# Will this change to a Trainium2 kernel pass its check?

The kernel runs 3 model parts in a row (mamba780, stable3, mt5d) on the 8 cores of one Trainium2 chip. It is written with Tile and Bass and kept as a source tree under src/, which a build step joins into one file. The check builds it, runs it in the instruction-level simulator with the race detector on, and compares the outputs with a reference. The source before the change passes.

## The change

~~~diff
--- a/src/schedule.py
+++ b/src/schedule.py
@@ -33,7 +33,7 @@
         s_load.cache(g, s.k, ins["stable3_k_past"], range(1))
         s_vectors = g.stream.vectors("s_vectors", nc.sync, s_load.vectors(s, ins))
         s_load.cache(g, s.k, ins["stable3_k_past"], range(1, 12))
-        s_load.projections(g, s, ins)
+        s_load.projections(g, s, ins, range(0, 3))
         switch(g, LOG_EXP)
         at.ready = consts.build(g)
         at.cleared = links.clear(g, m)
@@ -62,6 +62,10 @@
         switch(g, LOG_EXP)
     x.deal(m.every[:].bitcast(INT32), m.mine[:].bitcast(INT32), "R p S c -> S p R c")
     with g.section("turn a"):
+        s_load.head_weights(g, s, ins, at.pid)
+        s_load.rest_weights(g, s, ins, at.pid)
+        for names, tiles in ((("w_q", "w_k", "w_v"), (t.wq, t.wk, t.wv)), (("w_ck", "w_cv", "w_cq"), (t.wck, t.wcv, t.wcq))):
+            t_load.heads(g, ins, at.pid, names, tiles)
         turns.turn("ADADADADADADADAD")
     with g.section("mamba out"):
         finish.finish(g, m, at)
@@ -75,16 +79,15 @@
         own = s_load.residual(g, s, m.y0, nc.gpsimd.partition_id())
         s_norm.stats(g, s, at, m.y0)
         warm(g, 2, 14, m.y0)
+        nc.sync.wait_ge(g.dve.sem, at.arrived)
+        weights = s_load.projections(g, s, ins, range(3, 5))
         s_norm.norm(g, s, at, m.y0)
-        warm(g, 2, 4)
-        project.project(g, s, at)
+        warm(g, 2, 6)
+        project.project(g, s, at, weights)
         v_loads = s_load.cache(g, s.v, ins["stable3_v_past"], range(8))
         nc.sync.wait_ge(*own)
         nc.sync.wait_ge(g.pe.sem, at.h_read)
         v_loads += s_load.cache(g, s.v, ins["stable3_v_past"], range(8, 12))
-        s_load.head_weights(g, s, ins, at.pid)
-        t_load.heads(g, ins, at.pid, ("w_q", "w_k", "w_v"), (t.wq, t.wk, t.wv))
-        s_load.rest_weights(g, s, ins, at.pid)
         values.clear(g, s, at)
         project.turn(g, s, at)
         project.product(g, s, at)
@@ -107,10 +110,10 @@
         softmax.weights(g, s, at, 2)
         nc.sync.wait_ge(g.pe.sem, at.scored)
         t_load.rows(g, ins, "mem", t.mem)
-        t_load.heads(g, ins, at.pid, ("w_ck", "w_cv", "w_cq"), (t.wck, t.wcv, t.wcq))
-        for n in range(sc.THIRDS):
-            values.values(g, s, at, v_loads, n)
+        values.values(g, s, at, v_loads, 0)
+        values.values(g, s, at, v_loads, 1)
         values.new_weights(g, s, at)
+        values.values(g, s, at, v_loads, 2)
         values.finish(g, s, at)
     x.gather(s.every[:, :32 * sc.B].rearrange("p (r h b) -> p r h b", r=8, h=sc.HEADS), s.mix[:], "R p h b -> S p R h b")
     src = source.Source(g, t)
@@ -156,11 +159,10 @@
         cross_attention.mix(g, t, at)
         out.add(g, s.y_rest, s.x_rest, 2, mid, done)
     x.gather(every2, t.cmix[:], "R p t -> S p R t")
+    with g.section("clock b"):
+        warm(g, 7, 13)
     with g.section("cross out"):
-        done = out.multiply(g, s, s.wo_rest, 7, tail)
         halves = add_out.add_out(g, t, at, t.every2, t.wco, t.x1, t.x2)
-        out.add(g, s.y_rest, s.x_rest, 7, tail, done)
-    x.gather(t.rests[:], s.y_rest[:], "R p c -> S p R c")
     with g.section("forward"):
         g.stream.vectors("t_own", nc.sync, [(t.x2_own, t.x2_own[:], t.x2[:, bass.ds(at.pid * 96, 96)])], t.x2)
         t_norm.norm(g, t, at, t.x2, 2)
@@ -171,12 +173,15 @@
         forward.parts(g, t, at)
     x.deal(t.every3[:], t.parts[:], "R p S c -> S p R c")
     nc.sync.dma_start(out=by_core(outs[1][:, :768]), in_=t.x[:])
+    with g.section("last"):
+        done = out.multiply(g, s, s.wo_rest, 7, tail)
+        forward.finish(g, t)
+        out.add(g, s.y_rest, s.x_rest, 7, tail, done)
+    x.gather(t.last[:], t.y[:], "R p c -> S p R c")
+    x.gather(t.rests[:], s.y_rest[:], "R p c -> S p R c")
+    nc.sync.dma_start(out=by_core(outs[2][:, :]), in_=t.last[:])
     nc.sync.dma_start(out=by_core(outs[1][:, 768:1536]), in_=t.rests[:, :, :sc.MID_OUT])
     nc.sync.dma_start(out=by_core(outs[1][:, 1536:]), in_=t.rests[:, :, sc.MID_OUT:])
-    with g.section("last"):
-        forward.finish(g, t)
-    x.gather(t.last[:], t.y[:], "R p c -> S p R c")
-    nc.sync.dma_start(out=by_core(outs[2][:, :]), in_=t.last[:])
 def run(g, m, s, t, x, ins, outs):
     at = SimpleNamespace(pb={}, st={}, diag={}, powers={}, qb={})
     m.g_o = g.vectors.add(ins["mamba780_g_o"])
--- a/src/stable3/load.py
+++ b/src/stable3/load.py
@@ -8,11 +8,14 @@
         for s in range(2):
             loads.append((p.turn, p.turn[:, i, c.ROT * s:c.ROT * (s + 1)], get(name)[0:1, :].to_broadcast([c.B, c.ROT])))
     return loads
-def projections(g, p, ins):
-    for i, tile in enumerate(p.w):
+def projections(g, p, ins, groups):
+    tickets = {}
+    for i in groups:
+        tile, tickets[i] = p.w[i], []
         for j, name in enumerate(("w_q", "w_k", "w_v")):
             rows = ins["stable3_" + name].rearrange("(p k) c -> p k c", k=c.KT)[:, c.GROUP * i:c.GROUP * (i + 1), :]
-            g.stream.load(tile, tile[:, j], rows)
+            tickets[i].append(g.stream.load(tile, tile[:, j], rows))
+    return tickets
 def cache(g, tiles, source, loads=range(2 * c.PAIRS // c.IN_TILE)):
     tickets = []
     for first in (c.IN_LOAD * i for i in loads):
--- a/src/stable3/norm.py
+++ b/src/stable3/norm.py
@@ -27,24 +27,25 @@
     nc.scalar.wait_ge(act.sem, log)
     at.rstd = act.up(nc.scalar.activation(p.rstd[:], p.log[:], Act.Exp, scale=-0.5))
     g.finished(y0, p.sums, p.weights, p.mean, p.h, p.sq, p.var, p.mean2, p.log, p.rstd, k.eps6)
+PARTS = ((0, "D", range(0, 5)), (1, "A", range(5, 10)), (5, "D", range(10, 15)), (7, "A", range(15, 18)), (6, "D", range(18, c.KT)))
 def norm(g, p, at, y0):
-    nc, k, pe, act, dve, pool = g.nc, g.consts, g.pe, g.act, g.dve, g.pool
+    nc, k, pe, act, dve = g.nc, g.consts, g.pe, g.act, g.dve
     x = y0[:].rearrange("p r c -> p (r c)")
     nc.vector.wait_ge(act.sem, at.rstd)
     for out, cols in ((slice(0, c.INNER), slice(0, c.INNER)), (slice(c.INNER, c.D), slice(0, c.REPEAT))):
         at.h = dve.up(nc.vector.tensor_scalar(p.h[:, out], x[:, cols], p.mean[:], p.rstd[:], Alu.add, Alu.mult))
     nc.tensor.wait_ge(dve.sem, at.h)
-    for bank, tiles in ((0, range(0, 6)), (1, range(6, 14)), (5, range(14, c.KT))):
-        ps = g.arena.bank(bank, BF16)
+    for bank, letter, tiles in PARTS:
+        ps = g.arena.bank(bank)
         for i, kt in enumerate(tiles):
-            turned = nc.tensor.transpose(ps[:, 128 * i:128 * i + 128], p.h[:, kt::c.KT], k.ident[:])
+            turned = nc.tensor.matmul(ps[:, c.B * i:c.B * i + c.B], p.h[:, kt::c.KT], k.ident[:, 32:], start=True, stop=True)
         at.h_read = pe.up(turned)
-        (nc.scalar if bank == 1 else nc.vector).wait_ge(pe.sem, at.h_read)
+        (nc.scalar if letter == "A" else nc.vector).wait_ge(pe.sem, at.h_read)
         for i, kt in enumerate(tiles):
-            src, gain, bias = ps[:, 128 * i + 32:128 * i + 128], p.gain[:, 0, kt:kt + 1], p.gain[:, 1, kt:kt + 1]
-            if bank == 1:
+            src, gain, bias = ps[:, c.B * i:c.B * i + c.B], p.gain[:, 0, kt:kt + 1], p.gain[:, 1, kt:kt + 1]
+            if letter == "A":
                 at.ht_act = act.up(nc.scalar.activation(p.ht[:, kt, :], src, Act.Identity, scale=gain, bias=bias))
             else:
                 at.ht_dve = dve.up(nc.vector.tensor_scalar(p.ht[:, kt, :], src, gain, bias, Alu.mult, Alu.add))
-    g.finished(y0, p.mean, p.h, p.rstd, p.gain, p.ht, k.ident, g.arena.pairs[0], g.arena.pairs[2])
+    g.finished(y0, p.mean, p.h, p.rstd, p.gain, p.ht, k.ident, g.arena.pairs[0], g.arena.pairs[2], g.arena.pairs[3])
 
--- a/src/stable3/project.py
+++ b/src/stable3/project.py
@@ -1,11 +1,14 @@
 from concourse import mybir
 from src.stable3 import config as c
 Act, Alu, Axis = mybir.ActivationFunctionType, mybir.AluOpType, mybir.AxisListType
-def project(g, p, at):
+def project(g, p, at, tickets):
     nc, pe, act, dve = g.nc, g.pe, g.act, g.dve
     nc.tensor.wait_ge(dve.sem, at.ht_dve)
     nc.tensor.wait_ge(act.sem, at.ht_act)
     for kt in range(c.KT):
+        if kt % c.GROUP == 0:
+            for ticket in tickets.get(kt // c.GROUP, ()):
+                nc.tensor.wait_ge(*ticket)
         tile = p.w[kt // c.GROUP]
         for i in range(3):
             last = nc.tensor.matmul(g.arena.bank(2 + i)[:c.B, :c.OWN], p.ht[:, kt, :], tile[:, i, kt % c.GROUP, :],
~~~

## Review

The diff moves weight loads in src/schedule.py from after the norm to "turn a", splits s_load.projections into ranges 0-3 and 3-5, and adds a wait on at.arrived. Which sections, queues and earlier instructions surround those hunks in src/schedule.py?

~~~text
$ cat -n src/schedule.py | sed -n '14,93p'
14	from src.stable3 import keys, masks, out, project, queries, scores, softmax, values
15	from src.stable3 import load as s_load
16	from src.stable3 import norm as s_norm
17	Engine = mybir.EngineType
18	ORDERED = {Engine.PE, Engine.Activation, Engine.DVE, Engine.Pool}
19	INT32 = mybir.dt.int32
20	def by_core(columns):
21	    return columns.rearrange("t (r c) -> t r c", r=8)
22	def mamba(g, m, s, t, at, x, ins, outs, turns):
23	    nc = g.nc
24	    with g.section("mamba in"):
25	        at.x = g.stream.vectors("m_x", nc.scalar, [(m.x, m.x[:], ins["mamba780_x"][:, :])])
26	        at.early = g.stream.vectors("m_early", nc.scalar, m_load.early(m, ins))
27	        at.rows = g.stream.vectors("rows", nc.scalar, g.vectors.loads)
28	        at.pid = nc.sync.partition_id()
29	        at.late = g.stream.vectors("m_late", nc.sync, m_load.late(m, ins, at.pid))
30	        at.w_pair = g.stream.vectors("m_pair", nc.sync, m_load.pair(m, ins))
31	        m_load.gate(g, m, ins, at)
32	        m_load.weights(g, m, ins, at, at.pid)
33	        s_load.cache(g, s.k, ins["stable3_k_past"], range(1))
34	        s_vectors = g.stream.vectors("s_vectors", nc.sync, s_load.vectors(s, ins))
35	        s_load.cache(g, s.k, ins["stable3_k_past"], range(1, 12))
36	        s_load.projections(g, s, ins)
37	        switch(g, LOG_EXP)
38	        at.ready = consts.build(g)
39	        at.cleared = links.clear(g, m)
40	        queries.clear(g, s)
41	        masks.masks(g, s, at)
42	        s_norm.constants(g, s, s_vectors)
43	        conv.diagonals(g, m, at, range(3, 5), at.early, 7)
44	        m_norm.norm(g, m, at)
45	        decay.steps(g, m, at)
46	        warm(g, 5, 4)
47	        switch(g, EXP_TANH)
48	        conv.diagonals(g, m, at, range(0, 3), at.late, 6)
49	        at.pair = conv.conv(g, m, at, m.w_pair, at.w_pair, (3, 2), (4, 5))
50	        decay.fade(g, m, at)
51	        at.vectors = g.vectors.turn(g, at.rows, 7)
52	        gate.gate(g, m, at)
53	        links.links(g, m, at)
54	        conv.skips(g, m, at)
55	        at.val = conv.conv(g, m, at, m.w_val, at.w_val, (0, 3), (6, 7))
56	        warm(g, 5, 5)
57	        links.weighted(g, m, at)
58	        warm(g, 5, 3)
59	        mix.mix(g, m, at)
60	        warm(g, 5, 3)
61	        mix.parts(g, m, at)
62	        switch(g, LOG_EXP)
63	    x.deal(m.every[:].bitcast(INT32), m.mine[:].bitcast(INT32), "R p S c -> S p R c")
64	    with g.section("turn a"):
65	        turns.turn("ADADADADADADADAD")
66	    with g.section("mamba out"):
67	        finish.finish(g, m, at)
68	    x.gather(m.y0[:], m.y[:], "R p c -> S p R c")
69	    nc.gpsimd.dma_start(out=by_core(outs[0][:, :]), in_=m.y0[:])
70	    with g.section("turn b"):
71	        turns.turn("ADADADADADADAD")
72	def stable(g, m, s, t, at, x, ins, outs, turns):
73	    nc = g.nc
74	    with g.section("attention"):
75	        own = s_load.residual(g, s, m.y0, nc.gpsimd.partition_id())
76	        s_norm.stats(g, s, at, m.y0)
77	        warm(g, 2, 14, m.y0)
78	        s_norm.norm(g, s, at, m.y0)
79	        warm(g, 2, 4)
80	        project.project(g, s, at)
81	        v_loads = s_load.cache(g, s.v, ins["stable3_v_past"], range(8))
82	        nc.sync.wait_ge(*own)
83	        nc.sync.wait_ge(g.pe.sem, at.h_read)
84	        v_loads += s_load.cache(g, s.v, ins["stable3_v_past"], range(8, 12))
85	        s_load.head_weights(g, s, ins, at.pid)
86	        t_load.heads(g, ins, at.pid, ("w_q", "w_k", "w_v"), (t.wq, t.wk, t.wv))
87	        s_load.rest_weights(g, s, ins, at.pid)
88	        values.clear(g, s, at)
89	        project.turn(g, s, at)
90	        project.product(g, s, at)
91	        queries.queries(g, s, at)
92	        scores.scores(g, s, at, 0)
93	        scored = [at.scored]
~~~

Lines 75 to 87 show the old order: weights issued after the norm; hazards to decide are overlap of s.w, head, rest and t weights with live tiles, the at.arrived count, sync-queue blocking, banks 5, 6 and 7, and reordered values. Where in src is at.arrived set, and where do these weights and stream tickets live?

~~~text
$ grep -rnE 'arrived|def (load|vectors|bank|finished|head_weights|rest_weights|heads|turn|place|warm)\b|\b(wq|wck|wcv|wo_rest|w_rest|rests|last|y_rest|x_rest|ht)\b *=|tile\(' src
src/stable3/norm.py:14:    sums = at.arrived = dve.up(nc.vector.tensor_reduce(p.sums[:], x.rearrange("p (i c) -> p i c", i=3), Axis.X, Alu.add))
src/stable3/queries.py:20:                last = nc.tensor.transpose(ps[:, first:first + c.B], p.q[:, h, c.PAD + d:c.PAD + d + 128], k.ident[:c.B, :c.B])
src/stable3/values.py:35:            last = nc.tensor.matmul(mix[:cols, 2 * pair:2 * pair + 2, :], tile[:, first:first + cols], p.pb[:, n, s, i, :],
src/stable3/values.py:44:        last = nc.tensor.matmul(mix[:, h, :], p.v_new[:, c.HEAD * h:c.HEAD * h + c.HEAD], p.new_diag[:, h, :], start=False, stop=h == 3, skip_group_check=True)
src/stable3/project.py:11:            last = nc.tensor.matmul(g.arena.bank(2 + i)[:c.B, :c.OWN], p.ht[:, kt, :], tile[:, i, kt % c.GROUP, :],
src/stable3/project.py:15:def turn(g, p, at):
src/stable3/scores.py:16:            last = nc.tensor.matmul(banks[:, col:col + 8 * count], tile[:, chunk:chunk + 128], p.qb[:, done:done + count, :, 2 * pair:2 * pair + 2],
src/stable3/load.py:3:def vectors(p, ins):
src/stable3/load.py:23:def head_weights(g, p, ins, pid):
src/stable3/load.py:26:def rest_weights(g, p, ins, pid):
src/stable3/out.py:7:        last = g.nc.tensor.matmul(ps, p.every[:, c.B * i:c.B * i + 128], weights[:, i, cols], start=i == 0, stop=i == 31)
src/stable3/keys.py:7:    def turn(self, engines, warm_bank=None):
src/stable3/keys.py:21:                last = nc.tensor.transpose(ps[:, 128 * i:128 * i + 128], flat[:, 128 * i:128 * i + 128], g.consts.ident[:])
src/mamba780/mix.py:13:            last = nc.tensor.matmul(ps[:, m, :], p.vd[:, 2 * m + e, :], p.link[:, 2 * m + e, :], start=False, stop=e == 1)
src/mamba780/mix.py:29:            last = nc.tensor.matmul(ps, p.mg[:, m, :], p.w_o[:, m, 2 * c.OUT * i:2 * c.OUT * (i + 1)], start=m == 0, stop=m == c.TILES - 1)
src/mamba780/mix.py:37:        last = nc.tensor.matmul(ps, p.m2[:, m, :], k.ones[:], start=m == 0, stop=m == c.TILES - 1)
src/mamba780/decay.py:9:        last = nc.tensor.matmul(ps, p.xt[:, kt, :], p.w_dt[:, kt, :], start=kt == 0, stop=kt == c.KT - 1)
src/mamba780/links.py:27:        last = nc.tensor.transpose(ps[:, 128 * m:128 * m + 128], p.ut[:, m, :], k.ident[:])
src/mamba780/gate.py:11:            last = nc.tensor.matmul(ps[:, m, :], p.w_z[:, kt, 128 * m:128 * m + 128], p.xt[:, kt, :], start=kt == 0, stop=kt == c.KT - 1)
src/mamba780/conv.py:11:        last = nc.tensor.transpose(tp[:, c.TAPS * m:c.TAPS * m + c.TAPS], p.taps[:, 128 * m:128 * m + 128], k.ident[:c.TAPS, :c.TAPS])
src/mamba780/conv.py:40:            last = nc.tensor.matmul(ps[:, m, :], weights[:, kt, 128 * m:128 * m + 128], p.xt[:, kt, :], start=kt == 0, stop=kt == c.KT - 1)
src/mamba780/conv.py:51:            last = nc.tensor.matmul(ps[:, m - first, :], p.tap_diag[:, m, j, :], p.wide[:, m, j:j + 128], start=j == 0, stop=j == c.TAPS - 1)
src/mamba780/finish.py:8:    sq = at.arrived = dve.up(nc.vector.tensor_reduce(p.sq[:], p.every[:, :, c.OUT:].bitcast(F32).rearrange("p r c -> p (r c)"), Axis.X, Alu.add))
src/mamba780/finish.py:14:        last = nc.tensor.matmul(ps, k.ident[:], p.every[:, r, :c.OUT], start=r == 0, stop=r == 7)
src/common/clock.py:3:def warm(g, bank, count, behind=None):
src/common/section.py:15:    def finished(self, *tensors):
src/common/arena.py:29:    def bank(self, i, dtype=F32):
src/common/stream.py:10:    def load(self, tensor, out, source):
src/common/stream.py:23:    def vectors(self, name, engine, loads, *sources):
src/common/vectors.py:14:    def turn(self, g, ticket, bank):
src/mt5d/norm.py:21:            last = nc.tensor.transpose(ps[:, c.T * i:c.T * i + c.T], flat[:, 128 * kt:128 * kt + 128], k.ident[:c.T, :c.T])
src/mt5d/norm.py:45:        last = nc.tensor.matmul(ps, weights[:, kt, :], p.xt[:, kt, :], start=kt == 0, stop=kt == c.KT - 1)
src/mt5d/add_out.py:15:            last = nc.tensor.matmul(ps, every[:, c.T * r:c.T * r + c.T], weights[:, r, cols], start=False, stop=r == 7)
src/mt5d/source.py:6:    def turn(self, engines):
src/mt5d/source.py:15:                last = nc.tensor.transpose(ps[:, 128 * m:128 * m + 128], p.mem[:, m, 128 * kt:128 * kt + 128], g.consts.ident[:])
src/mt5d/source.py:28:            last = nc.tensor.matmul(ps, p.wck[:, kt, :], p.mt[:, kt, cols], start=kt == 0, stop=kt == c.KT - 1)
src/mt5d/source.py:39:                last = nc.tensor.matmul(ps[:, m, :], p.mt[:, kt, 128 * m:128 * m + 128], p.wcv[:, kt, :], start=kt == 0, stop=kt == c.KT - 1)
src/mt5d/own_attention.py:12:        last = nc.tensor.matmul(ps, p.xt[:, kt, :], p.wv[:, kt, :], start=kt == 0, stop=kt == c.KT - 1)
src/mt5d/own_attention.py:29:        last = nc.tensor.matmul(ps[:, i, :], p.qt[:, i, :], p.kt[:], start=False, stop=i == 1, skip_group_check=True)
src/mt5d/own_attention.py:48:        last = nc.tensor.transpose(pt[:, c.T * i:c.T * i + c.T], p.p[:, i, :], k.ident[:c.T, :c.T])
(50 lines in all)
~~~

The list shows at.arrived set at src/mamba780/finish.py:8 and again at src/stable3/norm.py:14, which runs before the new wait; stream.load is at src/common/stream.py:10, while placement was not shown. How does a stream ticket, with its semaphore and tile dependencies, get issued in lines 1 to 40?

~~~text
$ cat -n src/common/stream.py | sed -n '1,45p'
1	DEPTH = 8
2	class Stream:
3	    def __init__(self, tc):
4	        self.tc, self.nc = tc, tc.nc
5	        self.ring = [tc.alloc_semaphore(f"load{i}") for i in range(DEPTH)]
6	        self.counts, self.issued, self.done = [0] * DEPTH, 0, None
7	        self.flight = DEPTH
8	    def enter(self, done):
9	        self.counts, self.done = [0] * DEPTH, done
10	    def load(self, tensor, out, source):
11	        slot = self.issued % DEPTH
12	        sem = self.ring[slot]
13	        if self.counts[slot]:
14	            self.nc.sync.wait_ge(sem, self.counts[slot])
15	        before = (self.issued - self.flight) % DEPTH
16	        if self.flight < DEPTH and self.counts[before]:
17	            self.nc.sync.wait_ge(self.ring[before], self.counts[before])
18	        self.nc.sync.dma_start(out=out, in_=source).then_inc(sem, 16)
19	        self.issued += 1
20	        self.counts[slot] += 16
21	        self.done[(sem, self.counts[slot])] = [tensor[:]]
22	        return sem, self.counts[slot]
23	    def vectors(self, name, engine, loads, *sources):
24	        sem, count = self.tc.alloc_semaphore(name), 16 * len(loads)
25	        for _, out, source in loads:
26	            engine.dma_start(out=out, in_=source).then_inc(sem, 16)
27	        self.done[(sem, count)] = [t[:] for t in {id(t): t for t in [*sources, *(t for t, _, _ in loads)]}.values()]
28	        return sem, count
~~~

stream.py lines 8 to 22 show sync waiting for the earlier load of a ring slot, and counts reset at enter, so tickets hold only inside a section. Each section's handling of stream.enter and g.finished tensors decides tile release: what do lines 1 to 40 of src/common/section.py, named at line 15 in the list, do?

~~~text
$ cat -n src/common/section.py | sed -n '1,40p'
1	class Count:
2	    def __init__(self, tc, name):
3	        self.sem, self.n = tc.alloc_semaphore(name), 0
4	    def up(self, instruction):
5	        instruction.then_inc(self.sem, 1)
6	        self.n += 1
7	        return self.n
8	class Program:
9	    def __init__(self, tc, arena, consts, vectors, stream):
10	        self.tc, self.nc, self.arena, self.consts, self.vectors, self.stream = tc, tc.nc, arena, consts, vectors, stream
11	        self.pe, self.act, self.dve, self.pool = (Count(tc, n) for n in ("pe", "act", "dve", "pool"))
12	        self.open = None
13	    def section(self, name):
14	        return Section(self, name)
15	    def finished(self, *tensors):
16	        for count in (self.pe, self.act, self.dve, self.pool):
17	            if count.n:
18	                self.open.done.setdefault((count.sem, count.n), []).extend(t[:] for t in tensors)
19	class Section:
20	    def __init__(self, program, name):
21	        self.program, self.done = program, {}
22	        self.guard = program.tc.tile_critical(name=name, done=self.done)
23	    def __enter__(self):
24	        p = self.program
25	        for count in (p.pe, p.act, p.dve, p.pool):
26	            count.n = 0
27	        p.open = self
28	        p.stream.enter(self.done)
29	        self.guard.__enter__()
30	        return self
31	    def __exit__(self, *error):
32	        self.program.open = None
33	        return self.guard.__exit__(*error)
~~~

The next matter is memory: which lines of src place s.ht, wo_rest, the t weights, rests and last at offsets?

~~~text
$ grep -rnE 'wo_rest|wck|rests|\bht\b|\bwo_head\b|\"w\"|tile_at|offset|after=|alloc_sbuf|def plan|place' src
src/main.py:29:        inboxes = [m.every, m.y0, s.every, t.x, t.rests, t.every1, t.every2, t.every3, t.last]
src/stable3/norm.py:46:                at.ht_act = act.up(nc.scalar.activation(p.ht[:, kt, :], src, Act.Identity, scale=gain, bias=bias))
src/stable3/norm.py:48:                at.ht_dve = dve.up(nc.vector.tensor_scalar(p.ht[:, kt, :], src, gain, bias, Alu.mult, Alu.add))
src/stable3/norm.py:49:    g.finished(y0, p.mean, p.h, p.rstd, p.gain, p.ht, k.ident, g.arena.pairs[0], g.arena.pairs[2])
src/stable3/project.py:11:            last = nc.tensor.matmul(g.arena.bank(2 + i)[:c.B, :c.OWN], p.ht[:, kt, :], tile[:, i, kt % c.GROUP, :],
src/stable3/project.py:14:    g.finished(p.ht, *p.w, *g.arena.pairs[1:3])
src/stable3/plan.py:12:        take(first, "wo_head", [c.HEAD, 32, c.HEAD_OUT], BF16)
src/stable3/plan.py:13:        take(first, "wo_rest", [c.HEAD, 32, c.REST_OUT], BF16)
src/stable3/plan.py:20:            ("ht", [128, c.KT, c.B], BF16), ("q", [c.B, c.HEADS, 2 * c.PAD + c.HEAD], BF16), ("k_new", [c.B, c.HEADS, c.HEAD], BF16), ("straight", [c.B, 2, c.HEADS, 2 * c.ROT], F32), ("swap", [c.B, 2, c.HEADS, 2, c.ROT], F32), ("k_raw", [c.B, c.HEADS, c.HEAD], F32),
src/stable3/load.py:25:    g.stream.load(p.wo_head, p.wo_head[:], rows[:, :, bass.ds(pid * c.HEAD_OUT, c.HEAD_OUT)])
src/stable3/load.py:28:    g.stream.load(p.wo_rest, p.wo_rest[:, :, :c.MID_OUT], rows[:, :, bass.ds(pid * c.MID_OUT + 768, c.MID_OUT)])
src/stable3/load.py:29:    g.stream.load(p.wo_rest, p.wo_rest[:, :, c.MID_OUT:], rows[:, :, bass.ds(pid * c.TAIL_OUT + c.INNER, c.TAIL_OUT)])
src/schedule.py:110:        t_load.heads(g, ins, at.pid, ("w_ck", "w_cv", "w_cq"), (t.wck, t.wcv, t.wcq))
src/schedule.py:122:        out.add(g, s.y_head, s.x_head, 2, span, out.multiply(g, s, s.wo_head, 2, span))
src/schedule.py:154:        done = out.multiply(g, s, s.wo_rest, 2, mid)
src/schedule.py:160:        done = out.multiply(g, s, s.wo_rest, 7, tail)
src/schedule.py:163:    x.gather(t.rests[:], s.y_rest[:], "R p c -> S p R c")
src/schedule.py:174:    nc.sync.dma_start(out=by_core(outs[1][:, 768:1536]), in_=t.rests[:, :, :sc.MID_OUT])
src/schedule.py:175:    nc.sync.dma_start(out=by_core(outs[1][:, 1536:]), in_=t.rests[:, :, sc.MID_OUT:])
src/common/arena.py:17:        tensor = self.arena.nc.alloc_sbuf_tensor_at(name, list(shape), dtype, offset=self.arena.base + at)
src/mt5d/source.py:28:            last = nc.tensor.matmul(ps, p.wck[:, kt, :], p.mt[:, kt, cols], start=kt == 0, stop=kt == c.KT - 1)
src/mt5d/source.py:32:        g.finished(p.mt, p.wck, p.ckt, g.arena.pairs[0])
src/mt5d/plan.py:7:        for region, names in zip(gaps, (("wq", "wk"), ("wv", "wck", "wcv"), ("wcq",))):
src/mt5d/plan.py:15:            ("every3", [c.T, 8, c.OWN]), ("last", [c.T, 8, c.OWN]), ("rests", [c.T, 8, 224]),
src/build.py:3:The modules import each other as usual, by full path: "from src.common.arena import place", "from src.common import arena".
src/build.py:20:    return SRC.parent / (module.replace(".", "/") + ".py")
src/build.py:47:        self.prefix = "" if name == "src.main" else name.removeprefix("src.").replace(".", "_") + "__"
src/build.py:89:            self.edits.append((n.lineno, n.col_offset, n.end_col_offset, new))
src/build.py:95:                self.edit(n.lineno, n.col_offset, n.id, new)
src/build.py:103:                        self.edits.append((a.lineno, a.col_offset, a.end_col_offset, f"{a.name} as {self.prefix}{short}"))
src/build.py:105:                        self.edits.append((a.lineno, a.col_offset, a.end_col_offset, f"{a.name}, {short} as {self.prefix}{short}"))
src/build.py:108:            self.edits.append((n.lineno, n.col_offset, n.end_col_offset, "global " + ", ".join(self.prefix + x for x in n.names)))
src/build.py:112:            self.edit(n.lineno, line.index(n.name.encode(), line.index(b"class " if isinstance(n, ast.ClassDef) else b"def ", n.col_offset) + 4), n.name, self.prefix + n.name)
src/build.py:181:    def place(name):
src/build.py:186:                place(x)
src/build.py:191:            place(name)
src/build.py:195:        where.append((len(out), name.replace(".", "/") + ".py"))
~~~

src/stable3/plan.py:12-20 sets wo_head, wo_rest and ht, and section.py:15-18 records each finished tensor at the engine counts. Memory sharing decides the earlier loads and the wo_rest use moved to "last": which regions do lines 1 to 50 of that plan assign?

~~~text
$ cat -n src/stable3/plan.py | sed -n '1,50p'
1	from src.common.arena import BF16, F32
2	from src.stable3 import config as c
3	class Plan:
4	    def __init__(self, r):
5	        def take(region, name, shape, dtype):
6	            tensor = region.take("s_" + name, shape, dtype)
7	            setattr(self, name, tensor)
8	        keys, values, first, second, third = (x.again() for x in (r.keys, r.values, r.first, r.second, r.third))
9	        self.k = [keys.take(f"s_k{i}", [128, c.IN_TILE * c.ROW], BF16) for i in range(c.PAIRS // c.IN_TILE)]
10	        self.v = [values.take(f"s_v{i}", [128, c.IN_TILE * c.ROW], BF16) for i in range(c.PAIRS // c.IN_TILE)]
11	        self.w = [third.take(f"s_w{i}", [128, 3, c.GROUP, c.OWN], BF16) for i in range(c.KT // c.GROUP)]
12	        take(first, "wo_head", [c.HEAD, 32, c.HEAD_OUT], BF16)
13	        take(first, "wo_rest", [c.HEAD, 32, c.REST_OUT], BF16)
14	        take(r.values.again(49920), "h", [128, c.D], BF16)
15	        take(second, "every", [c.HEAD, 32 * c.B + 32], BF16)
16	        for name, shape, dtype in (
17	            ("gb", [128, 2, c.KT], BF16), ("gain", [128, 2, c.KT], F32), ("turn", [c.B, 2, 2 * c.ROT], BF16),
18	            ("sums", [128, 3], F32), ("weights", [128, 3], F32), ("mean", [128, 1], F32), ("sq", [128, 2], F32), ("var", [128, 1], F32), ("mean2", [128, 1], F32),
19	            ("log", [128, 1], F32), ("rstd", [128, 1], F32),
20	            ("ht", [128, c.KT, c.B], BF16), ("q", [c.B, c.HEADS, 2 * c.PAD + c.HEAD], BF16), ("k_new", [c.B, c.HEADS, c.HEAD], BF16), ("straight", [c.B, 2, c.HEADS, 2 * c.ROT], F32), ("swap", [c.B, 2, c.HEADS, 2, c.ROT], F32), ("k_raw", [c.B, c.HEADS, c.HEAD], F32),
21	            ("v_new", [c.B, c.OWN], BF16), ("s_new", [c.B, c.HEADS], F32),
22	            ("new", [128, c.THIRDS], F32), ("top", [128, c.THIRDS], F32), ("shift_by", [128, c.THIRDS], F32), ("total", [128, c.THIRDS], F32),
23	            ("p_new", [128, c.THIRDS], F32), ("inverse", [128, c.THIRDS], F32),
24	            ("by_seq", [c.B, 2, 16], F32),
25	            ("third", [c.B, c.THIRDS], F32),
26	            ("by_pair", [128, 16, 2], F32),
27	            ("by_head", [128, 2, 2], F32),
28	            ("by_side", [128, 2], F32),
29	            ("x_head", [c.B, c.HEAD_OUT], BF16), ("x_rest", [c.B, c.REST_OUT], BF16),
30	        ):
31	            take(r.rest, name, shape, dtype)
32	        work = r.third.again()
33	        for name, shape, dtype in (
34	            ("product", [c.B, c.HEADS, c.HEAD], F32), ("s_spread", [c.B, 2, 2, 16, 2], F32), ("qb", [128, 12, c.HEADS, c.B], BF16),
35	            ("mask", [128, c.LOW, 2, 16], F32), ("st", [128, c.THIRDS, c.SPAN], F32), ("e", [128, c.THIRDS, c.SPAN], BF16), ("p", [128, c.THIRDS, c.SPAN], BF16),
36	            ("pb", [128, c.THIRDS, c.LOW, c.IN_THIRD, 2 * c.HEADS], BF16), ("p_spread", [128, c.THIRDS, 32], F32),
37	            ("new_diag", [c.B, c.HEADS, c.B], BF16), ("mix", [c.HEAD, c.HEADS, c.B], BF16),
38	            ("y_head", [c.B, c.HEAD_OUT], BF16), ("y_rest", [c.B, c.REST_OUT], BF16),
39	        ):
40	            take(work, name, shape, dtype)
41	        self.spare = work
42	        self.gaps = [second, first, r.rest]
~~~

plan.py:8-13 puts s.w over third and wo_head and wo_rest over first, each restarted with again(). Tiles of the mamba stage may lie there too, since the loads now start before "mamba out" (schedule.py:66). Which mamba tiles, such as m.every and m.y0, lie in which regions of src/mamba780/plan.py?

~~~text
$ cat -n src/mamba780/plan.py | sed -n '1,50p'
1	from src.common.arena import BF16, F32
2	from src.mamba780 import config as c
3	class Plan:
4	    def __init__(self, r):
5	        self.tensors = []
6	        work = r.values.again()
7	        def take(region, name, shape, dtype):
8	            tensor = region.take("m_" + name, shape, dtype, self.tensors)
9	            setattr(self, name, tensor)
10	        first, second = r.first.again(), r.second.again()
11	        take(first, "w_pair", [128, c.KT, 256], BF16)
12	        take(first, "w_val", [128, c.KT, c.OWN], BF16)
13	        take(first, "w_z", [128, c.KT, c.OWN], BF16)
14	        take(second, "w_o", [128, c.TILES, c.D], BF16)
15	        for name, shape, dtype in (
16	            ("x", [128, c.D], BF16), ("x_own", [128, c.OUT], BF16), ("w_dt", [128, c.KT, c.HEADS], BF16),
17	            ("g_a", [128, c.KT], BF16), ("skip", [128, c.HEADS], BF16),
18	            ("dt_bias", [128, c.HEADS], BF16), ("a_log", [128, c.HEADS], BF16), ("taps", [c.TAPS, 5 * 128], BF16),
19	            ("xt", [128, c.KT, 128], BF16), ("junk", [128, c.D], BF16), ("ssq", [128, 1], F32), ("rstd", [128, 1], F32),
20	            ("log", [128, 1], F32), ("rdiag", [128, 128], F32), ("rb", [128, 128], F32),
21	            ("z", [128, c.HEADS], F32), ("z_abs", [128, c.HEADS], F32), ("z_exp", [128, c.HEADS], F32), ("z_log", [128, c.HEADS], F32),
22	            ("dt", [128, c.HEADS], F32), ("ea", [128, c.HEADS], F32), ("adt", [128, c.HEADS], F32),
23	            ("adt_up", [128, c.HEADS, 128], F32), ("fade", [128, c.HEADS, 128], BF16),
24	            ("taps_t", [128, 5 * c.TAPS], F32), ("tap_diag", [128, 5, c.TAPS, 128], BF16), ("skip_diag", [128, c.TILES, 128], BF16),
25	            ("wide", [128, 5, 3 + 128], BF16), ("tanh", [128, 5, 128], F32), ("ut", [128, 5, 128], BF16),
26	            ("gm", [128, 128], BF16), ("link", [128, c.HEADS, 128], BF16), ("vd", [128, c.HEADS, 128], BF16),
27	            ("gate", [128, c.TILES, 128], F32), ("gate_tanh", [128, c.TILES, 128], F32), ("sg", [128, c.TILES, 128], F32),
28	            ("sgo", [128, c.TILES, 128], F32), ("m", [128, c.TILES, 128], BF16), ("mg", [128, c.TILES, 128], BF16),
29	            ("m2", [128, c.TILES, 128], BF16), ("mine", [128, 8, c.PART], BF16),
30	            ("sq", [128, 1], F32), ("sq_log", [128, 1], F32), ("r2", [128, 1], F32), ("y", [128, c.OUT], BF16),
31	        ):
32	            take(work, name, shape, dtype)
33	        inbox = r.values.again(55040)
34	        take(inbox, "every", [128, 8, c.PART], BF16)
35	        take(inbox, "y0", [128, 8, c.OUT], BF16)
~~~

The mamba plan puts w_pair, w_val and w_z in first, w_o in second, and every and y0 in values at 55040. gaps of stable3/plan.py:42 continue second, first and rest. Where does src/mt5d/plan.py, whose line 7 splits the heads over gaps, put wq to wcq, every2, x, rests and last?

~~~text
$ cat -n src/mt5d/plan.py | sed -n '1,60p'
1	from src.common.arena import BF16, F32
2	from src.mt5d import config as c
3	class Plan:
4	    def __init__(self, r, spare, gaps):
5	        def take(region, name, shape, dtype):
6	            setattr(self, name, region.take("t_" + name, shape, dtype))
7	        for region, names in zip(gaps, (("wq", "wk"), ("wv", "wck", "wcv"), ("wcq",))):
8	            for name in names:
9	                take(region, name, [128, c.KT, c.OWN if name.endswith("v") else c.QK], BF16)
10	        keys, values = r.keys.again(), r.values.again()
11	        for name, shape in (
12	            ("mem", [128, c.MT, c.D]), ("wo", [c.OWN, 8, c.D]), ("wco", [c.OWN, 8, c.D]),
13	            ("wg", [128, c.KT, c.HID]), ("wu", [128, c.KT, c.HID]), ("wd", [128, c.HT, c.D]),
14	            ("x", [c.T, 8, c.OWN]), ("every1", [c.OWN, 8 * c.T]), ("every2", [c.OWN, 8 * c.T]),
15	            ("every3", [c.T, 8, c.OWN]), ("last", [c.T, 8, c.OWN]), ("rests", [c.T, 8, 224]),
16	        ):
17	            take(keys, name, shape, BF16)
18	        for name, shape in (
19	            ("qt", [128, 2, c.T]),
20	            ("v", [c.T, 2, c.OWN]),
21	            ("cv", [128, c.MT, 2, c.OWN]),
22	            ("hide", [c.T, 2, c.T]),
23	        ):
24	            take(spare, name, shape, BF16)
25	        for name, shape, dtype in (
26	            ("junk", [c.T, c.D], BF16), ("ssq", [c.T, 1], F32), ("log", [c.T, 1], F32), ("rstd", [c.T, 1], F32), ("rdiag", [c.T, c.T], F32),
27	            ("rb", [128, c.T], F32), ("xt", [128, c.KT, c.T], BF16), ("kt", [128, c.T], BF16),
28	            ("top", [c.T, 2], F32), ("tops", [c.T, 4], F32), ("bias", [c.T, 2], F32), ("total", [c.T, 2], F32), ("totals", [c.T, 4], F32), ("inverse", [c.T, 2], F32),
29	            ("e", [c.T, 2, c.T], BF16), ("p", [c.T, 2, c.T], BF16), ("pt", [c.T, 2 * c.T], BF16), ("mix", [c.OWN, c.T], BF16),
30	            ("mt", [128, c.KT, c.MEM], BF16), ("ckt", [128, c.MEM], BF16), ("ce", [c.T, 2, c.MEM], BF16), ("cp", [c.T, 2, c.MEM], BF16),
31	            ("cpt", [128, 2, c.MT * c.T], BF16), ("cmix", [c.OWN, c.T], BF16),
32	            ("x1", [c.T, c.D], BF16), ("x2", [c.T, c.D], BF16), ("x2_own", [c.T, c.OWN], BF16),
33	            ("gate", [128, c.HT, c.T], F32), ("act", [128, c.HT, c.T], F32), ("up", [128, c.HT, c.T], F32), ("hid", [128, c.HT, c.T], BF16),
34	            ("parts", [c.T, 8, c.OWN], BF16), ("y", [c.T, c.OWN], BF16),
35	        ):
36	            take(values, name, shape, dtype)
~~~

src/mt5d/plan.py:7-9 puts wq, wk after s.every, wv, wck, wcv after wo_rest, and wcq in rest; the regions second and first also hold the mamba tiles w_o and w_pair, w_val, w_z. The diff also moves values.new_weights before third 2. Which engines, banks and waits do values.clear, values, new_weights and finish use in src/stable3/values.py?

~~~text
$ cat -n src/stable3/values.py | sed -n '1,62p'
1	from concourse import mybir
2	from src.stable3 import config as c
3	Alu = mybir.AluOpType
4	def clear(g, p, at):
5	    nc, pe, pool = g.nc, g.pe, g.pool
6	    nc.gpsimd.wait_ge(pe.sem, at.qkv)
7	    at.pb_zero = pool.up(nc.gpsimd.memset(p.pb[:], 0.0))
8	    pool.up(nc.gpsimd.memset(p.every[:, 32 * c.B:], 0.0))
9	    g.finished(p.pb, p.every)
10	def new_weights(g, p, at):
11	    nc, k, pe, dve = g.nc, g.consts, g.pe, g.dve
12	    shape = [128, c.THIRDS, 32]
13	    nc.vector.wait_ge(dve.sem, at.p_new)
14	    pairs = p.by_pair[:].rearrange("p i q -> p (i q)").unsqueeze(1).to_broadcast(shape)
15	    spread = dve.up(nc.vector.tensor_tensor(p.p_spread[:], pairs, p.p_new[:].unsqueeze(2).to_broadcast(shape), Alu.mult))
16	    nc.tensor.wait_ge(dve.sem, spread)
17	    ps = g.arena.bank(6)[:c.B, :c.HEADS]
18	    done = pe.up(nc.tensor.matmul(ps, p.p_spread[:].rearrange("p n i -> p (n i)"), p.by_head[:].rearrange("p a l -> p (a l)"), start=True, stop=True))
19	    nc.vector.wait_ge(pe.sem, done)
20	    shape = [c.B, c.HEADS, c.B]
21	    at.new_diag = dve.up(nc.vector.tensor_tensor(p.new_diag[:], k.ident32[:c.B, :c.B].unsqueeze(1).to_broadcast(shape), ps.unsqueeze(2).to_broadcast(shape), Alu.mult))
22	    g.finished(p.p_spread, p.by_pair, p.p_new, p.by_head, p.new_diag, k.ident32, g.arena.pairs[3])
23	def values(g, p, at, tickets, n):
24	    nc, pe, dve = g.nc, g.pe, g.dve
25	    mix = g.arena.bank(5)[:, :c.HEADS * c.B].rearrange("p (h b) -> p b h", h=c.HEADS)
26	    nc.tensor.wait_ge(dve.sem, at.pb[n])
27	    for i in range(c.IN_THIRD):
28	        pair = c.IN_THIRD * n + i
29	        if pair % c.IN_LOAD == 0:
30	            nc.tensor.wait_ge(*tickets[pair // c.IN_LOAD])
31	        tile = p.v[pair // c.IN_TILE]
32	        for s in range(c.LOW):
33	            first, edge = c.ROW * (pair % c.IN_TILE) + c.HEAD * s, (pair % c.IN_LOAD, s) == (c.IN_LOAD - 1, c.LOW - 1)
34	            cols = c.HEAD if edge else 128
35	            last = nc.tensor.matmul(mix[:cols, 2 * pair:2 * pair + 2, :], tile[:, first:first + cols], p.pb[:, n, s, i, :],
36	                                    start=(pair, s) == (0, 0), stop=False, skip_group_check=True)
37	    pe.up(last)
38	    g.finished(p.pb, *p.v[2 * n:2 * n + 2], g.arena.pairs[2])
39	def finish(g, p, at):
40	    nc, pe, act, dve = g.nc, g.pe, g.act, g.dve
41	    mix = g.arena.bank(5)[:c.HEAD, :c.HEADS * c.B].rearrange("p (h b) -> p h b", h=c.HEADS)
42	    nc.tensor.wait_ge(dve.sem, at.new_diag)
43	    for h in range(c.HEADS):
44	        last = nc.tensor.matmul(mix[:, h, :], p.v_new[:, c.HEAD * h:c.HEAD * h + c.HEAD], p.new_diag[:, h, :], start=False, stop=h == 3, skip_group_check=True)
45	    done = pe.up(last)
46	    nc.vector.wait_ge(pe.sem, done)
47	    dve.up(nc.vector.tensor_copy(p.mix[:], mix))
48	    g.finished(p.v_new, p.new_diag, p.mix, g.arena.pairs[2])
~~~

values.py:6-8 puts the pool memsets behind at.qkv, and in new_weights the PE waits for spread before its bank 6 matmul; spread is later than pb on the DVE in program order if softmax sets it (softmax not read). The ring semaphores, whose Python counts enter sets back to 0, are now used again in "turn a" while earlier loads may fly. What do docs say of tile_critical, done and semaphores?

~~~text
$ grep -rnE 'tile_critical|done=|critical section|critical'"'"'s' docs
(library or docs, not printed)
~~~

docs/trainium-docs/programming-models/02-tile.md lines 118 to 160 describe sections, without and with done; by line 147 the values in done are counted from where a section begins, which lets several sections use one semaphore. Do lines 132 to 166 say how entry waits, ring sharing while loads fly and accesses inside the section order "turn a" and "attention"?

~~~text
$ cat -n docs/trainium-docs/programming-models/02-tile.md | sed -n '132,168p'
(library or docs, not printed)
~~~

By 02-tile.md line 157, for a semaphore listed in done, the count at entry is added to the body's own wait_ge, and an increment is held back for the full count of the section before; by line 153, with done, Tile has each instruction of the body wait until prior work on the tensors which that instruction touches is over. Open: GROUP, KT and B against plan.py:11, at.qkv, and the operations that "last" now holds. Which src lines set those sizes, the at.qkv count, and the finished lists and waits of multiply and add?

~~~text
$ grep -rnE '\bGROUP\b|^(KT|D|B|OWN|HEADS)\b|at\.qkv|at\.pb\[|at\.p_new|finished\([^)]*(p\.every|y_rest|weights\b|residual|every3|p\.y\b|, out)|def (add|multiply|finish|warm)\b|wait_ge\(g?\.?pe\.sem, done\)' src
src/stable3/norm.py:29:    g.finished(y0, p.sums, p.weights, p.mean, p.h, p.sq, p.var, p.mean2, p.log, p.rstd, k.eps6)
src/stable3/queries.py:23:        engine.wait_ge(pe.sem, done)
src/stable3/masks.py:18:    g.finished(p.by_seq, p.third, p.by_pair, p.by_head, p.by_side, p.weights, k.ident32)
src/stable3/config.py:1:B = 96
src/stable3/config.py:3:D = 2560
src/stable3/config.py:5:KT = D // 128
src/stable3/config.py:6:GROUP = 4
src/stable3/config.py:7:HEADS = 4
src/stable3/config.py:12:OWN = HEADS * HEAD
src/stable3/values.py:6:    nc.gpsimd.wait_ge(pe.sem, at.qkv)
src/stable3/values.py:9:    g.finished(p.pb, p.every)
src/stable3/values.py:13:    nc.vector.wait_ge(dve.sem, at.p_new)
src/stable3/values.py:19:    nc.vector.wait_ge(pe.sem, done)
src/stable3/values.py:26:    nc.tensor.wait_ge(dve.sem, at.pb[n])
src/stable3/values.py:39:def finish(g, p, at):
src/stable3/values.py:46:    nc.vector.wait_ge(pe.sem, done)
src/stable3/project.py:9:        tile = p.w[kt // c.GROUP]
src/stable3/project.py:11:            last = nc.tensor.matmul(g.arena.bank(2 + i)[:c.B, :c.OWN], p.ht[:, kt, :], tile[:, i, kt % c.GROUP, :],
src/stable3/project.py:13:    at.qkv = pe.up(last)
src/stable3/project.py:17:    nc.scalar.wait_ge(pe.sem, at.qkv)
src/stable3/project.py:20:    nc.vector.wait_ge(pe.sem, at.qkv)
src/stable3/plan.py:11:        self.w = [third.take(f"s_w{i}", [128, 3, c.GROUP, c.OWN], BF16) for i in range(c.KT // c.GROUP)]
src/stable3/load.py:14:            rows = ins["stable3_" + name].rearrange("(p k) c -> p k c", k=c.KT)[:, c.GROUP * i:c.GROUP * (i + 1), :]
src/stable3/softmax.py:10:    nc.scalar.wait_ge(pe.sem, done)
src/stable3/softmax.py:35:    at.p_new = dve.up(nc.vector.tensor_tensor(p.p_new[:, one], p.p_new[:, one], p.inverse[:, one], Alu.mult))
src/stable3/softmax.py:40:        at.pb[n] = dve.up(nc.vector.transpose(p.pb[quad, n, :, :, 2 * quarter:2 * quarter + 2], p.p[quad, n, :].rearrange("p (s x) -> p s x", s=c.LOW)))
src/stable3/out.py:4:def multiply(g, p, weights, bank, cols):
src/stable3/out.py:9:    g.finished(p.every, weights, g.arena.pairs[bank // 2])
src/stable3/out.py:11:def add(g, y, x, bank, cols, done):
src/stable3/out.py:12:    g.nc.vector.wait_ge(g.pe.sem, done)
src/stable3/keys.py:26:            engine.wait_ge(pe.sem, done)
src/mamba780/mix.py:15:    nc.vector.wait_ge(pe.sem, done)
src/mamba780/mix.py:32:        (nc.scalar if i % 2 else nc.vector).wait_ge(pe.sem, done)
src/mamba780/mix.py:39:    nc.vector.wait_ge(pe.sem, done)
src/mamba780/norm.py:15:        nc.vector.wait_ge(pe.sem, done)
src/mamba780/norm.py:35:    nc.vector.wait_ge(pe.sem, done)
src/mamba780/config.py:1:D = 1536
src/mamba780/config.py:2:KT = D // 128
src/mamba780/config.py:3:OWN = 3072 // 8
src/mamba780/config.py:6:HEADS = 6
(72 lines in all)
~~~

The grep showed D 2560 and GROUP 4, so KT is 20 and p.w has five tiles; at.qkv is project's last matmul, p_new precedes pb in softmax.py:35-40, and out.py:9-12 lists tiles and waits. Unread and therefore open: forward.finish, the exchange, warm and load internals. Does the changed kernel pass the check with these points left open?

## Verdict

1. Weight loads move to "turn a"; s.w[3:5] load in "attention"; the norm uses five banks; third 2, the tail product and the gathers move.
2. The moved loads overlie m.w_pair, m.w_val, m.w_z and m.w_o (mamba780/plan.py:11-14) or lie after other tiles. By 02-tile.md:154, with done, tensors that alloc_sbuf_tensor_at placed on shared bytes under different names (none with an SBTensorHandle built by the kernel) are aliases, and, between sections and where a section begins or ends, accesses to them are ordered as overlapping accesses to a single tensor would be. The ring semaphores are listed in done (stream.py:21), so by line 157 their counts at entry are added to the body's own wait_ge, and an increment waits for the previous section's count; ring reuse is likely safe.
3. s.w[3:5] follow at.arrived, reassigned by stats (stable3/norm.py:14) before the wait. PE waits for each ticket; stream.py:13-14 serializes each slot. pb shares the region but is cleared behind at.qkv (values.py:6, project.py:13). Sync waits for h_read afterwards, and h_read does not need the tickets, so this order has no cycle.
4. KT is 2560/128=20, GROUP 4, so five tiles. Five 96-column F32 results take 5*96*4=1920 bytes, within a 2048-byte bank. The final ht_act and ht_dve cover all parts; pairs[3] is listed.
5. In new_weights the PE waits for spread, a later DVE count than pb[2] (softmax.py:40), before its bank 6 matmul, and the DVE waits for that matmul (values.py:16-21).
6. No mt5d tile in plan.py:7-36 is placed over s.every, wo_rest, x_rest or y_rest; multiply lists its tiles and bank, and add waits for done (out.py:9-12).
7. The unread forward.finish, warm and exchange internals remain open, with the gather order weighing most; likely no failure.

Forecast: passes.

## The check

~~~text
tile_stack_mamba780_stable3_mt5d.py: 43 modules, 1554 lines
Relative error of output 0 in the simulator: 3.768e-03
Relative error of output 1 in the simulator: 4.823e-03
Relative error of output 2 in the simulator: 7.775e-03
1 passed
~~~

## What the pass rests on

The check passed, with relative errors 3.768e-03, 4.823e-03 and 7.775e-03, so the points left open caused no failure. The ticket wait in src/stable3/project.py stands as the one in-section order between the s.w[3:5] loads and their matmuls, by the lines read. Does the check fail when that wait alone is removed?

The PE wait on each ticket in project.project makes the matmuls with p.w[3] and p.w[4] follow the six loads that sync issues in the same "attention" section. By 02-tile.md:118 a section's body is raw Bass, and no waits are put by Tile between the instructions of that body, so likely none orders these loads and matmuls. Without the ticket waits the PE waits for ht_dve and ht_act, which do not include these loads, and the DMA writes and the matmul reads of both tiles are unordered. The race detector should report a data race, or the read check should find unwritten bytes first.

~~~diff
--- a/src/stable3/project.py
+++ b/src/stable3/project.py
@@ -8,7 +8,7 @@
     for kt in range(c.KT):
         if kt % c.GROUP == 0:
             for ticket in tickets.get(kt // c.GROUP, ()):
-                nc.tensor.wait_ge(*ticket)
+                pass
         tile = p.w[kt // c.GROUP]
         for i in range(3):
             last = nc.tensor.matmul(g.arena.bank(2 + i)[:c.B, :c.OWN], p.ht[:, kt, :], tile[:, i, kt % c.GROUP, :],
~~~

The build should succeed and the run should fail with a RaceCondition on s_w3 or s_w4 between a load on the sync queue and a PE matmul; an uninitialized read of the same tile is the less likely message.

~~~text
tile_stack_mamba780_stable3_mt5d.py: 43 modules, 1554 lines
E   concourse.bass_interp.WorkerRaceCondition: Worker process crashed during simulation: 1 (exit code 1), 2 (exit code 1), 3 (exit code 1), 4 (exit code 1), 5 (exit code 1), 6 (exit code 1), 7 (exit code 1), 8 (exit code 1)
E   Worker 1 raised bass_rust.RaceCondition: Single-core race (core 0)
E   READ(timed_kernel/s_w3_170) without proper synchronization with prior op WRITE(timed_kernel/s_w3_170) that updates load7 to 80, but this READ only waited on load7 >= 48. The prior op is SDMA packets on HWDGE queue of SP (qSPDynamicHW) engines 0,1,2,3,4,5,6,7,8,9,10,11,12,13,14,15 (#49 on engine 0).
E   Prior Instruction I-1237 :  SP DMACopy wait:S[load7]>=64 out=[dt.bfloat16@timed_kernel/s_w3_170_set:[[3840, 128], [1, 1280]]] in=[dt.bfloat16@stable3_w_q_set+3840:[[6400, 128], [1, 1280]]] queue=qSPDynamicHW mode=Copy oob_is_err=True cce_op=AluOpType.bypass single_packet=False ant_dge_precooked=True  update:S[load7]+=16 layer=timed_kernel
E   Current Instruction I-1336 :  PE Matmult out=[dt.float32@pair1_set:[[1024, 96], [1, 320]]] in=[dt.bfloat16@timed_kernel/s_w3_170_set:[[3840, 128], [1, 320]], dt.bfloat16@timed_kernel/s_ht_187_set+1152:[[1920, 128], [1, 96]]] start_tensor_calc=False stop_tensor_calc=False tile_size=(128, 128) tile_position=(0, 0)  layer=timed_kernel
E   Prior WRITE AP: PhysicalAccessPattern(ap=[[3840, 128], [1, 1280]], offset=0, dtype=dt.bfloat16, dynamic_ap_info=None, memref='timed_kernel/s_w3_170', memsetref='timed_kernel/s_w3_170_set', shape_register=None, bass_ap=None)
E   Current READ AP: PhysicalAccessPattern(ap=[[3840, 128], [1, 320]], offset=0, dtype=dt.bfloat16, dynamic_ap_info=None, memref='timed_kernel/s_w3_170', memsetref='timed_kernel/s_w3_170_set', shape_register=None, bass_ap=None)
E   Shadow view of prior WRITE:802
E   Shadow view of current READ:959
E   Prior Instruction Traceback:
E     File "test_sim_stack_mamba780_stable3_mt5d.py", line 1161, in test_tile_stack_mamba780_stable3_mt5d
E       _rtest()
E     File "test_sim_stack_mamba780_stable3_mt5d.py", line 867, in test_tile_stack_mamba780_stable3_mt5d
E       _ret = tile_stack_mamba780_stable3_mt5d_kernel(tc, ins, outs)
E     File "src/main.py:33, in tile_stack_mamba780_stable3_mt5d_kernel
E       schedule__run(g, m, s, t, common_exchange__Exchange(cc), ins, outs)
E     File "src/schedule.py:191, in schedule__run
E       src = schedule__stable(g, m, s, t, at, x, ins, outs, turns)
E     File "src/schedule.py:83, in schedule__stable
E       weights = stable3_load__projections(g, s, ins, range(3, 5))
E     File "src/stable3/load.py:17, in stable3_load__projections
E       tickets[i].append(g.stream.load(tile, tile[:, j], rows))
E     File "src/common/stream.py:18, in load
E       self.nc.sync.dma_start(out=out, in_=source).then_inc(sem, 16)
E   Current Instruction Traceback:
E     File "test_sim_stack_mamba780_stable3_mt5d.py", line 1161, in test_tile_stack_mamba780_stable3_mt5d
E       _rtest()
E     File "test_sim_stack_mamba780_stable3_mt5d.py", line 867, in test_tile_stack_mamba780_stable3_mt5d
E       _ret = tile_stack_mamba780_stable3_mt5d_kernel(tc, ins, outs)
E     File "src/main.py:33, in tile_stack_mamba780_stable3_mt5d_kernel
E       schedule__run(g, m, s, t, common_exchange__Exchange(cc), ins, outs)
E     File "src/schedule.py:191, in schedule__run
E       src = schedule__stable(g, m, s, t, at, x, ins, outs, turns)
E     File "src/schedule.py:86, in schedule__stable
E       stable3_project__project(g, s, at, weights)
E     File "src/stable3/project.py:14, in stable3_project__project
E       last = nc.tensor.matmul(g.arena.bank(2 + i)[:stable3_config__B, :stable3_config__OWN], p.ht[:, kt, :], tile[:, i, kt % stable3_config__GROUP, :],
E   caused by RuntimeError: in instruction I-1336: OpDebugInfo(OpDebugInfoData { op_name: None, tensorizer_id: None, filename: Some("tile_stack_mamba780_stable3_mt5d.py"), lineno: Some(1008), bass_funcname: Some("stable3_project__project"), kernel_name: Some("test_tile_stack_mamba780_stable3_mt5d:timed_kernel"), 
E   (The other workers' errors are in this exception's `raised`, and on stderr.)
1 failed
~~~

## Why

The change issues the loads of s.w[3] and s.w[4] from the sync queue inside "attention", where project.project reads both tiles. By 02-tile.md line 118, Tile puts no waits between the instructions of a tile_critical() section's body. In src/stable3/project.py the PE waits for each ticket, a ring semaphore and its count, before the group's first matmul. With those waits the check passed; with them alone removed, worker 1 raised a RaceCondition on s_w3: the load updates load7 to 80, the matmul had only waited for load7 >= 48. The runs do not isolate the norm's banks, the loads in "turn a" or the reordered values and gathers. Loads of s.w issued in "mamba in" and read in "attention" passed without ticket waits; those issued in "attention" passed with them and, on s_w3, raced without.

Read before the verdict: src/schedule.py:14-93, src/common/stream.py:1-45, src/common/section.py:1-40, src/stable3/plan.py:1-50, src/mamba780/plan.py:1-50, src/mt5d/plan.py:1-60, src/stable3/values.py:1-62, docs/trainium-docs/programming-models/02-tile.md:132-168.
